# Will this change to a Trainium2 kernel pass its check?

The kernel runs 3 model parts in a row (tinystar, lstm, stablelm) on the 8 cores of one Trainium2 chip. It is written with Tile and Bass and kept as a source tree under src/, which a build step joins into one file. The check builds it, runs it in the instruction-level simulator with the race detector on, and compares the outputs with a reference. The source before the change passes.

## The change

~~~diff
--- a/src/common/order.py
+++ b/src/common/order.py
@@ -1,11 +1,11 @@
 from concourse import mybir
 from src.common.types import BANK_F32, F32, P
+SYNC = mybir.DependencyInfo(mybir.DependencyClass.Sync, mybir.DependencyReason.DATA)
 HAND = {mybir.EngineType.PE, mybir.EngineType.Activation, mybir.EngineType.DVE}
 def by_hand(tc, engines=HAND):
     return tc.manual_schedule(engines=engines)
 def after(tc, later, earlier, why):
-    sync = mybir.DependencyInfo(mybir.DependencyClass.Sync, mybir.DependencyReason.DATA)
-    tc.add_manual_dep(later.ins, earlier.ins.name, sync, reason=why)
+    tc.add_manual_dep(later.ins, earlier.ins.name, SYNC, reason=why)
 def keep_warm(env, bank, count):
     scratch = env.arena.bank(bank, [P, BANK_F32], F32, "warm")
     for _ in range(count):
--- a/src/common/stream.py
+++ b/src/common/stream.py
@@ -1,20 +1,28 @@
-RING = 8
+from src.common.order import SYNC
+RING, DEPTH = 2, 3
 class Stream:
     def __init__(self, env):
-        self.env, self.count = env, 0
-        self.ring = [env.tc.alloc_semaphore(f"stream{i}") for i in range(RING)]
-    def issue(self, loads, limit=None):
-        for n, (tile, parts) in enumerate(loads, 1):
-            sem = self.ring[self.count % RING]
+        self.env, self.count, self.gate = env, 0, None
+        self.ring = [[env.tc.alloc_semaphore(f"stream{i}_{j}") for j in range(DEPTH)] for i in range(RING)]
+    def hold(self, inst):
+        self.gate = inst
+    def issue(self, loads):
+        for tile, parts in loads:
+            pieces = [piece for part in parts for piece in cut(*part)]
+            sems = self.ring[self.count % RING][: len(pieces)]
             self.count += 1
-            with self.env.tc.tile_critical(done={(sem, 16 * sum(cuts for _, _, cuts in parts)): [tile]}):
-                for part, source, cuts in parts:
-                    size = part.shape[1] // cuts
-                    for i in range(cuts):
-                        at = slice(i * size, (i + 1) * size)
-                        self.env.nc.sync.dma_start(out=part[:, at], in_=source[:, at]).then_inc(sem, 16)
-            if n == limit:
-                return
+            done = {(sem, 16 * len(pieces[i::DEPTH])): [tile] for i, sem in enumerate(sems)}
+            with self.env.tc.tile_critical(done=done):
+                if self.gate is not None:
+                    self.env.tc.add_manual_dep(self.env.tc.active_crit_inst, self.gate.ins.name, SYNC, reason="stream hold")
+                    self.gate = None
+                for n, (out, source) in enumerate(pieces):
+                    if n >= DEPTH:
+                        self.env.nc.sync.wait_ge(sems[n % DEPTH], 16 * (n // DEPTH))
+                    self.env.nc.sync.dma_start(out=out, in_=source).then_inc(sems[n % DEPTH], 16)
+def cut(part, source, cuts):
+    size = part.shape[1] // cuts
+    return [(part[:, i * size : (i + 1) * size], source[:, i * size : (i + 1) * size]) for i in range(cuts)]
 def blocks(source):
     return source.rearrange("(k p) n -> p k n", p=128)
 
--- a/src/lstm/layer.py
+++ b/src/lstm/layer.py
@@ -34,10 +34,12 @@
         return lambda k: self.trail[:, k, (i - 1) * c.SEQS : i * c.SEQS]
     def open_pair(self, m):
         self.gates = Gates(self.env, self.w, m)
-    def drive(self, m):
-        self.gates.drive(self.x, range(4))
-    def step(self, i):
-        state = advance(self.env, self.gates.recur(i, self.state(i)), self.cell)
+    def drive(self, **which):
+        return self.gates.drive(self.x, **which)
+    def recur(self, i):
+        return self.gates.recur(i, self.state(i))
+    def step(self, i, gates=None):
+        state = advance(self.env, gates or self.recur(i), self.cell)
         self.env.exchange.gather(self.trail[:, :, i * c.SEQS : (i + 1) * c.SEQS], state[:])
     def whole(self, j, banks):
         return WholeBlock(self.env, self.w, j, banks)
--- a/src/lstm/step.py
+++ b/src/lstm/step.py
@@ -8,14 +8,20 @@
         for i, acc in enumerate(self.acc):
             env.nc.tensor.matmul(acc[:], lhsT=w.gates[:], rhs=w.pick[:, 2 * i : 2 * i + 2, :], start=True, stop=True)
     def add(self, out, lhs, rhs):
-        self.env.nc.tensor.matmul(out, lhsT=lhs, rhs=rhs, start=False, stop=True, skip_group_check=True)
-    def drive(self, x, gates):
-        for g in gates:
+        return self.env.nc.tensor.matmul(out, lhsT=lhs, rhs=rhs, start=False, stop=True, skip_group_check=True)
+    def drive(self, x, steps=2, first=0):
+        if steps == 2:
+            runs = [(x[h][:, slot : slot + n], slice(at * c.CHUNK, (at + n) * c.CHUNK)) for h, slot, n, at in c.runs(3 * self.pair, 3)]
+        else:
+            runs = []
+            for at, n in ((0, 64), (64, 32)) if not first else ((96, 32), (128, 64)):
+                (h, slot, _, _), off = c.runs(3 * self.pair + at // c.CHUNK, 1)[0], at % c.CHUNK
+                runs.append((x[h][:, slot : slot + 1, :, off : off + n], slice(at, at + n)))
+        for g in range(4):
             for k in range(c.KB):
-                for half, slot, n, before in c.runs(3 * self.pair, 3):
-                    cols = slice(before * c.CHUNK, (before + n) * c.CHUNK)
-                    src = x[half][:, slot : slot + n, k % c.X_BLOCKS, :]
-                    self.add(self.acc[g // 2][:, g % 2, cols], self.w.w_in[:, k, g, :], src)
+                for src, cols in runs:
+                    last = self.add(self.acc[g // 2][:, g % 2, cols], self.w.w_in[:, k, g, :], src[:, :, k % c.X_BLOCKS, :])
+        return last
     def recur(self, i, state):
         cols = slice((i % 2) * c.SEQS, (i % 2 + 1) * c.SEQS)
         for g in range(4):
--- a/src/schedule.py
+++ b/src/schedule.py
@@ -33,18 +33,21 @@
 def tokens(env, tiny, lstm, stable, ins, homes):
     w, stream = tiny.w, env.stream
     tiny.begin(ins)
-    for loads in (w[0].attention_loads, w[0].up_loads, w[0].down_loads, w[1].attention_loads):
+    stream.issue(w[0].query_loads())
+    stream.hold(tiny.project(0))
+    for loads in (w[0].out_loads, w[0].up_loads, w[0].down_loads, w[1].query_loads, w[1].out_loads):
         stream.issue(loads())
-    tiny.attention(0)
+    tiny.attend(0)
     lstm.begin()
     stable.begin()
     stream.issue(w[1].up_loads())
     tiny.mlp_up(0)
     stream.issue(w[1].down_loads())
     tiny.mlp_down(0)
+    stream.hold(tiny.project(1))
     stream.issue(lstm.w.gate_loads())
     stream.issue(lstm.w.out_loads())
-    tiny.attention(1)
+    tiny.attend(1)
     env.exchange.open(lstm.shared() + stable.shared() + homes, 14)
     stream.issue(stable.w.qkv_loads())
     tiny.mlp_up(1)
@@ -52,19 +55,19 @@
 def steps(env, tiny, lstm, stable, y0, y1, outs):
     nc = env.nc
     keys = stable.keys.turn()
-    def fill(chain, budget):
-        while budget > 0:
-            cost = next(chain, None) if chain else None
+    def run(chain, spare):
+        for cost in chain:
+            if cost is None:
+                break
             if cost == "keys":
-                for _ in keys:
-                    pass
-                continue
-            if cost is None:
-                chain = None
-                cost = next(keys, None)
+                turn(1e9)
+        turn(spare)
+    def turn(spare):
+        while spare > 0:
+            cost = next(keys, None)
             if cost is None:
                 return
-            budget -= cost
+            spare -= cost
     def store_x(x):
         nc.scalar.dma_start(out=outs[1][0:P, :], in_=x[:, 0:1024])
     with by_hand(env.tc):
@@ -75,27 +78,27 @@
         store_tokens(env, y0, outs[0])
         stable.open()
         lstm.open_pair(0)
-        lstm.drive(0)
-        env.nc.scalar.preload_act_table_set("exp_and_others")
-        lstm.step(0)
-        fill(None, GAP + 1.5)
+        first = lstm.recur(0)
+        nc.scalar.preload_act_table_set("exp_and_others")
+        env.stream.hold(lstm.drive(steps=1, first=0))
+        stable.keys.begin()
+        lstm.step(0, first)
+        lstm.drive(steps=1, first=1)
+        turn(2.5)
         lstm.step(1)
         block = lstm.whole(0, (4, 5))
         block.residual(lstm.x)
         chain = stable.chain(block, store_x, lstm.trail, outs[2])
         lstm.open_pair(1)
-        lstm.drive(1)
-        fill(None, 1.5)
+        lstm.drive()
         for i in range(2, lstm_config.STEPS):
             lstm.step(i)
             if i % 2 and i + 1 < lstm_config.STEPS:
                 lstm.open_pair((i + 1) // 2)
-                lstm.drive((i + 1) // 2)
-                fill(chain, GAP - 1.0)
-            else:
-                fill(chain, GAP + 1.0)
-        for _ in range(40):
-            fill(chain, 1.0)
+                lstm.drive()
+            run(chain, 1.8)
+        for _ in range(6):
+            run(chain, 0.0)
     finish_rows(env, lstm, y1, outs[1])
 def finish_rows(env, lstm, y1, out):
     nc, arena = env.nc, env.arena
--- a/src/stablelm/attend.py
+++ b/src/stablelm/attend.py
@@ -5,16 +5,17 @@
 def scores(env, qz, kts):
     nc, arena = env.nc, env.arena
     sc = arena.tile("s.sc", [P, 2, 2, c.SEQS], F32)
+    columns = qz[:].rearrange("p h r b -> p (h r) b")
     for n, bank in enumerate(RAW_BANKS):
-        raw = arena.bank(bank, [P, PER_BANK, 2, 8], F32, "raw")
+        raw = arena.bank(bank, [P, 2, 8, PER_BANK], F32, "raw")
         for i in range(PER_BANK):
             b = n * PER_BANK + i
             for blk in range(2):
                 lhs = kts[b // c.PER][:, b % c.PER, blk, :]
-                nc.tensor.matmul(raw[:, i, blk, :], lhsT=lhs, rhs=qz[:, b].rearrange("p h r -> p (h r)"), start=True, stop=True)
+                nc.tensor.matmul(raw[:, blk, :, i], lhsT=lhs, rhs=columns[:, :, b], start=True, stop=True)
             if i % 16 == 15:
                 yield 1.0
-        picked = raw[:].rearrange("p b k (h r) -> p h k r b", h=c.HEADS)
+        picked = raw[:].rearrange("p k (h r) b -> p h k r b", h=c.HEADS)
         seqs = slice(n * PER_BANK, (n + 1) * PER_BANK)
         for h in range(c.HEADS):
             rows = slice(32 * h, 32 * h + 32)
@@ -54,7 +55,6 @@
     return p, pnew
 def turn_weights(env, p, pz):
     nc = env.nc
-    to = pz[:].rearrange("p b k h r -> p h k r b")
     for k in range(2):
         turned = env.arena.bank(5 - k, [P, 2, P], BF16, "pt")
         for r in range(2):
@@ -62,18 +62,19 @@
         for h in range(c.HEADS):
             rows = slice(32 * h, 32 * h + 32)
             if k:
-                nc.scalar.copy(to[rows, h, k], turned[rows])
+                nc.scalar.copy(pz[rows, k, h], turned[rows])
             else:
-                nc.vector.tensor_copy(to[rows, h, k], turned[rows])
+                nc.vector.tensor_copy(pz[rows, k, h], turned[rows])
 def products(env, vs, pz):
     nc, out = env.nc, []
+    columns = pz[:].rearrange("p k h r b -> p k (h r) b")
     for n in range(2):
-        acc = env.arena.bank(6 + n, [P, 64, c.HEADS, 2], F32, "pv")
+        acc = env.arena.bank(6 + n, [P, 8, 64], F32, "pv")
         for i in range(64):
             b = 64 * n + i
             for blk in range(2):
                 v = vs[b // c.PER][:, b % c.PER, blk * P : (blk + 1) * P]
-                nc.tensor.matmul(acc[:, i], lhsT=v, rhs=pz[:, b, blk].rearrange("p h r -> p (h r)"), start=blk == 0, stop=blk == 1)
+                nc.tensor.matmul(acc[:, :, i], lhsT=v, rhs=columns[:, blk, :, b], start=blk == 0, stop=blk == 1)
             if i % 16 == 15:
                 yield 1.0
         out.append(acc)
@@ -94,7 +95,7 @@
     mix = arena.tile("s.mix", [P, 2, c.SEQS], BF16)
     for n, acc in enumerate(accs):
         seqs = slice(64 * n, 64 * n + 64)
-        by_head = acc[:].rearrange("p b h r -> p h r b")
+        by_head = acc[:].rearrange("p (h r) b -> p h r b", h=c.HEADS)
         nc.scalar.copy(odd[:, :, seqs], by_head[64:128, :, 1])
         nc.vector.tensor_add(half[:, :, seqs], half[:, :, seqs], by_head[0:64, :, 0])
         for par in range(2):
--- a/src/stablelm/layer.py
+++ b/src/stablelm/layer.py
@@ -13,7 +13,7 @@
     def begin(self):
         self.w.biases()
     def open(self):
-        self.qz = self.env.arena.tile("s.qz", [P, c.SEQS, c.HEADS, 2], BF16)
+        self.qz = self.env.arena.tile("s.qz", [P, c.HEADS, 2, c.SEQS], BF16)
         self.env.nc.gpsimd.memset(self.qz[:], 0.0)
     def chain(self, block, store_x, trail, out):
         env, nc, w = self.env, self.env.nc, self.w
@@ -43,7 +43,7 @@
         self.keys.limit = c.PIECES
         yield "keys"
         sc = yield from attend.scores(env, self.qz, self.keys.kt)
-        pz = env.arena.tile("s.pz", [P, c.SEQS, 2, c.HEADS, 2], BF16)
+        pz = env.arena.tile("s.pz", [P, 2, c.HEADS, 2, c.SEQS], BF16)
         nc.gpsimd.memset(pz[:], 0.0)
         self.load_values(vs, values, c.PIECES)
         env.stream.issue(w.out_loads())
--- a/src/stablelm/load.py
+++ b/src/stablelm/load.py
@@ -42,10 +42,11 @@
         load = cache_piece(self.env, self.past, f"s.k{i % c.KEY_RING}", i)
         self.raw[i] = load[0]
         self.env.stream.issue([load])
+    def begin(self):
+        for i in range(c.KEY_RING):
+            self.load(i)
     def turn(self):
         env, nc = self.env, self.env.nc
-        for i in range(c.KEY_RING):
-            self.load(i)
         for i in range(c.PIECES):
             while i >= self.limit:
                 yield None
@@ -55,7 +56,7 @@
                 for b in range(4):
                     for blk in range(2):
                         nc.tensor.transpose(turned[:, b, blk, :], self.raw[i][:, 4 * n + b, blk * P : (blk + 1) * P], env.consts.ident[:])
-                if n % 2:
+                if (i * (c.PER // 4) + n) % 3 == 2:
                     nc.scalar.copy(kt[:, 4 * n : 4 * n + 4], turned[:])
                 else:
                     nc.vector.tensor_copy(kt[:, 4 * n : 4 * n + 4], turned[:])
--- a/src/stablelm/qkv.py
+++ b/src/stablelm/qkv.py
@@ -61,7 +61,6 @@
     return dup
 def turn_queries(env, dup, qz):
     nc = env.nc
-    to = qz[:].rearrange("p b h r -> p r h b")
     for i in range(2):
         turned = env.arena.bank(BANKS[i], [P, 2, P], BF16, "qt")
         for h in range(2):
@@ -70,7 +69,7 @@
         for r in range(2):
             rows = slice(64 * r, 64 * r + 64)
             if i:
-                nc.scalar.copy(to[rows, r, heads], turned[rows])
+                nc.scalar.copy(qz[rows, heads, r], turned[rows])
             else:
-                nc.vector.tensor_copy(to[rows, r, heads], turned[rows])
+                nc.vector.tensor_copy(qz[rows, heads, r], turned[rows])
 
--- a/src/tinystar/config.py
+++ b/src/tinystar/config.py
@@ -12,6 +12,7 @@
 GROUP = 4
 GROUPS = HEADS // GROUP
 MASK_ROW, PEAK_ROW = 64, 96
-COL = dict(g_a=(0, KB, P), b_a=(12, KB, P), b_k=(24, 1, HEAD), b_v=(26, 1, HEAD), g_m=(28, KB, P), b_m=(40, KB, P), b_up=(52, HB, P))
+COL = dict(g_a=(0, KB, P), b_a=(12, KB, P), b_k=(24, 1, HEAD), b_v=(26, 1, HEAD), g_m=(0, KB, P), b_m=(12, KB, P), b_up=(24, HB, P))
+STACKS = ("g_a", "b_a", "b_k", "b_v"), ("g_m", "b_m", "b_up")
 ROW = dict(b_q=0, b_o=32, b_down=64)
 
--- a/src/tinystar/layer.py
+++ b/src/tinystar/layer.py
@@ -30,36 +30,43 @@
     def begin(self, ins):
         env = self.env
         self.x = load_tokens(env, ins["tinystar_x"])
+        env.biases = Biases(env, ins)
         query_rows(env, self.q)
-        env.biases = Biases(env, ins)
-        env.biases.turn()
+        self.masks = triangles(env)
         env.nc.gpsimd.memset(self.v[:, :, c.HEAD :], 1.0)
-        self.masks = triangles(env)
-        key_rows(env, self.kv, self.own)
-    def attention(self, l):
+    def project(self, l):
         env, w, x, q, own, raw = self.env, self.w[l], self.x, self.q, self.own, self.raw[l]
         with by_hand(env.tc):
-            keep_warm(env, 2, 12)
-            env.nc.gpsimd.memset(q[c.PEAK_ROW : c.PEAK_ROW + 1], 0.0)
+            keep_warm(env, 2, 16)
+            if not l:
+                env.biases.turn(0)
             h = norm(env, x, w, "g_a", "b_a")
             keys_values(env, w, h, own)
             env.exchange.gather(raw[:].rearrange("e r two t -> e r (two t)"), own[0 : c.HEAD].rearrange("e two t -> e (two t)"))
             queries(env, w, h, q)
+            env.nc.gpsimd.memset(q[c.PEAK_ROW : c.PEAK_ROW + 1], 0.0)
+            if not l:
+                key_rows(env, self.kv, own)
+                env.biases.turn(1)
             env.nc.scalar.preload_act_table_set("natural_log_exp_and_others")
-            out = env.arena.tile("t.mix", [P, c.KB, P], BF16)
-            att = Attention(env, q, self.kv, own, self.masks, self.v, out)
+            self.mixed = env.arena.tile("t.mix", [P, c.KB, P], BF16)
+            self.att = Attention(env, q, self.kv, own, self.masks, self.v, self.mixed)
             for g in range(c.GROUPS):
-                att.peak_own(g)
-            keep_warm(env, 6, 6)
+                self.att.peak_own(g)
+            keep_warm(env, 6, 10)
             for half in range(2):
-                env.nc.vector.tensor_copy(self.kv[0 : c.HEAD, 0, half], raw[:, :, 0, half * c.CHUNK : (half + 1) * c.CHUNK])
+                there = env.nc.vector.tensor_copy(self.kv[0 : c.HEAD, 0, half], raw[:, :, 0, half * c.CHUNK : (half + 1) * c.CHUNK])
             turn_values(env, raw, own, self.v)
-            att.run()
-            add_product(env, x, lambda b: out[:, b, :], lambda b, cols: w.o[:, b, cols], c.KB, env.biases.row("b_o", l))
+        return there
+    def attend(self, l):
+        env, w = self.env, self.w[l]
+        with by_hand(env.tc):
+            self.att.run()
+            add_product(env, self.x, lambda b: self.mixed[:, b, :], lambda b, cols: w.o[:, b, cols], c.KB, env.biases.row("b_o", l))
     def mlp_up(self, l):
         env, w = self.env, self.w[l]
         with by_hand(env.tc):
-            keep_warm(env, 5, 14)
+            keep_warm(env, 5, 16)
             h = norm(env, self.x, w, "g_m", "b_m")
             env.nc.scalar.preload_act_table_set("gelu_apprx_tanh_and_others")
             self.hid = env.arena.tile("t.hid", [P, c.HB, P], BF16)
--- a/src/tinystar/load.py
+++ b/src/tinystar/load.py
@@ -6,7 +6,7 @@
     raw = arena.tile("t.xin", [P, c.WIDTH], BF16)
     for i in range(2):
         rows = env.ds(env.pid * c.CHUNK + i * c.TOKENS // 2, c.CHUNK)
-        nc.scalar.dma_start(out=raw[i * c.CHUNK : (i + 1) * c.CHUNK, :], in_=x_in[rows, :])
+        nc.sync.dma_start(out=raw[i * c.CHUNK : (i + 1) * c.CHUNK, :], in_=x_in[rows, :])
     x = arena.tile("t.x", [P, c.WIDTH], F32)
     nc.vector.tensor_copy(x[:], raw[:])
     return x
@@ -14,22 +14,28 @@
     def __init__(self, env, ins):
         nc, arena, self.env = env.nc, env.arena, env
         get = lambda name: ins["tinystar_" + name]
-        self.stack = arena.tile("t.stack", [P, P], BF16)
-        nc.gpsimd.memset(self.stack[:], 0.0)
-        for name, (at, n, width) in c.COL.items():
-            rows = get(name).rearrange("l (n p) -> (l n) p", p=width)
-            nc.scalar.dma_start(out=self.stack[at : at + c.LAYERS * n, 0:width], in_=rows)
         self.rows = arena.tile("t.rows", [P, c.LAYERS, c.WIDTH], BF16)
-        for name, at in c.ROW.items():
-            nc.scalar.dma_start(out=self.rows[at : at + 1], in_=get(name).unsqueeze(0))
-        self.cols = arena.tile("t.cols", [P, P], F32)
-    def turn(self):
+        self.stacks, self.cols = [], []
+        for i, names in enumerate(c.STACKS):
+            stack = arena.tile(f"t.stack{i}", [P, P], BF16)
+            nc.gpsimd.memset(stack[:], 0.0)
+            for name in names:
+                at, n, width = c.COL[name]
+                rows = get(name).rearrange("l (n p) -> (l n) p", p=width)
+                nc.scalar.dma_start(out=stack[at : at + c.LAYERS * n, 0:width], in_=rows)
+            self.stacks.append(stack)
+            self.cols.append(arena.tile(f"t.cols{i}", [P, P], F32))
+            for name in ("b_q", "b_o") if i == 0 else ("b_down",):
+                at = c.ROW[name]
+                nc.scalar.dma_start(out=self.rows[at : at + 1], in_=get(name).unsqueeze(0))
+    def turn(self, i):
         turned = self.env.arena.bank(7, [P, P], BF16, "cols")
-        self.env.nc.tensor.transpose(turned[:], self.stack[:], self.env.consts.ident[:])
-        self.env.nc.vector.tensor_copy(self.cols[:], turned[:])
+        self.env.nc.tensor.transpose(turned[:], self.stacks[i][:], self.env.consts.ident[:])
+        self.env.nc.vector.tensor_copy(self.cols[i][:], turned[:])
     def col(self, name, l):
         at, n, width = c.COL[name]
-        return self.cols[0:width, at + l * n : at + (l + 1) * n]
+        cols = next(t for t, names in zip(self.cols, c.STACKS) if name in names)
+        return cols[0:width, at + l * n : at + (l + 1) * n]
     def row(self, name, l):
         at = slice(c.ROW[name], c.ROW[name] + 1)
         return self.rows[at, l], self.env.consts.ones[at]
@@ -37,24 +43,26 @@
     def __init__(self, env, ins, l):
         self.env, self.l = env, l
         self.source = lambda name: ins["tinystar_" + name][l]
-    def attention_loads(self):
+    def query_loads(self):
         arena, w, l = self.env.arena, self.source, self.l
         self.kv = arena.tile(f"t.wkv{l}", [P, 2, c.KB, c.HEAD], BF16)
         yield self.kv, [(self.kv[:, i], blocks(w(name)), 1) for i, name in enumerate(("w_k", "w_v"))]
         self.q = arena.tile(f"t.wq{l}", [P, c.KB, c.WIDTH], BF16)
-        yield self.q, [(self.q[:], blocks(w("w_q")), 6)]
+        yield self.q, [(self.q[:], blocks(w("w_q")), 3)]
+    def out_loads(self):
+        arena, w, l = self.env.arena, self.source, self.l
         self.o = arena.tile(f"t.wo{l}", [P, c.KB, c.WIDTH], BF16)
-        yield self.o, [(self.o[:], blocks(w("w_o")), 6)]
+        yield self.o, [(self.o[:], blocks(w("w_o")), 3)]
     def up_loads(self):
         self.up = []
         for i in range(c.PIECES):
             t = self.env.arena.tile(f"t.wup{self.l}.{i}", [P, c.HIDDEN], BF16)
             self.up.append(t)
-            yield t, [(t[:], self.source("w_up")[i * P : (i + 1) * P, :], 3)]
+            yield t, [(t[:], self.source("w_up")[i * P : (i + 1) * P, :], 2)]
     def down_loads(self):
         self.down, n = [], c.DOWN_BLOCKS * P
         for i in range(c.PIECES):
             t = self.env.arena.tile(f"t.wdown{self.l}.{i}", [P, c.DOWN_BLOCKS, c.WIDTH], BF16)
             self.down.append(t)
-            yield t, [(t[:], blocks(self.source("w_down")[i * n : (i + 1) * n, :]), 4)]
+            yield t, [(t[:], blocks(self.source("w_down")[i * n : (i + 1) * n, :]), 2)]
 
--- a/src/tinystar/plan.py
+++ b/src/tinystar/plan.py
@@ -19,8 +19,10 @@
         Region("t.raw0", 8 * 256 * 2, "begin", "t0.att"),
         Region("t.raw1", 8 * 256 * 2, "begin", "t1.att"),
         Region("t.rows", c.LAYERS * c.WIDTH * 2, "begin", "t1.down"),
-        Region("t.cols", 128 * 4, "begin", "t1.down"),
-        Region("t.stack", 128 * 2, "begin", "begin"),
+        Region("t.cols0", 128 * 4, "begin", "t1.down"),
+        Region("t.cols1", 128 * 4, "begin", "t1.down"),
+        Region("t.stack0", 128 * 2, "begin", "begin"),
+        Region("t.stack1", 128 * 2, "begin", "begin"),
         Region("t.out", c.WIDTH * 2, "hand", "early"),
     ]
     out += [Region(f"t.p{i}", 1024, "begin", "t1.att") for i in range(6)]
~~~

## Review

This listing asks which files src/ holds, so that the arena, the regions, the stream, the exchange and the callers of the changed functions can be located.

~~~text
$ wc -l src/*
    1 src/NAME
  206 src/build.py
   56 src/common/arena.py
   27 src/common/consts.py
   12 src/common/env.py
   33 src/common/exchange.py
   36 src/common/norm.py
   12 src/common/order.py
   19 src/common/stream.py
   10 src/common/types.py
   19 src/lstm/config.py
   48 src/lstm/layer.py
   45 src/lstm/load.py
   51 src/lstm/output.py
   25 src/lstm/plan.py
   40 src/lstm/step.py
   11 src/main.py
  122 src/schedule.py
  102 src/stablelm/attend.py
   14 src/stablelm/config.py
   76 src/stablelm/layer.py
   66 src/stablelm/load.py
   38 src/stablelm/plan.py
   75 src/stablelm/qkv.py
  139 src/tinystar/attend.py
   16 src/tinystar/config.py
   74 src/tinystar/layer.py
   59 src/tinystar/load.py
   39 src/tinystar/masks.py
   14 src/tinystar/mlp.py
   38 src/tinystar/plan.py
   38 src/tinystar/project.py
 1561 total
~~~

The listing showed 32 files, with src/common/arena.py and three plan.py files that likely place memory. This read asks how arena.py turns a region with a first and last phase into addresses, and when a region is released.

~~~text
$ cat -n src/common/arena.py | sed -n '1,56p'
1	import random
2	from dataclasses import dataclass
3	from src.common.types import BANK_BYTES
4	SBUF_BYTES = 182 * 1024
5	ALIGN = 64
6	TRIES = 20000
7	@dataclass(frozen=True)
8	class Region:
9	    name: str
10	    bytes: int
11	    first: str
12	    last: str
13	def first_fit(order):
14	    placed, where = [], {}
15	    for name, size, first, last in order:
16	        offset = 0
17	        for lo, hi in sorted((o, o + s) for o, s, b, e in placed if b <= last and first <= e):
18	            if offset + size <= lo:
19	                break
20	            offset = max(offset, hi)
21	        placed.append((offset, size, first, last))
22	        where[name] = offset
23	    return where, max(o + s for o, s, _, _ in placed)
24	def layout(regions, stages, limit):
25	    at = {s: n for n, s in enumerate(stages)}
26	    order = [(r.name, -(-r.bytes // ALIGN) * ALIGN, at[r.first], at[r.last]) for r in regions]
27	    assert len({r[0] for r in order}) == len(order), "arena: a region is listed twice"
28	    order.sort(key=lambda r: (-r[3], r[2], -r[1]))
29	    where, high = first_fit(order)
30	    rand = random.Random(0)
31	    for _ in range(TRIES):
32	        if high <= limit:
33	            return where
34	        other = order[:]
35	        other.insert(rand.randrange(len(other)), other.pop(rand.randrange(len(other))))
36	        there, top = first_fit(other)
37	        if top <= high:
38	            order, where, high = other, there, top
39	    raise ValueError(f"arena: the plan needs {high} bytes, {limit} are there")
40	class Arena:
41	    def __init__(self, tc, stack, regions, stages):
42	        self.tc, self.nc = tc, tc.nc
43	        self.regions = {r.name: r for r in regions}
44	        self.where = layout(regions, stages, SBUF_BYTES)
45	        self.sbuf = stack.enter_context(tc.sbuf_pool(name="arena", bufs=1))
46	        self.psum = stack.enter_context(tc.psum_pool(name="banks", bufs=1))
47	    def tile(self, name, shape, dtype):
48	        size = dtype_bytes(dtype)
49	        for n in shape[1:]:
50	            size *= n
51	        assert size <= self.regions[name].bytes, f"{name}: {size} bytes asked, {self.regions[name].bytes} planned"
52	        return self.sbuf.tile(list(shape), dtype, name=name.replace(".", "_"), tag=name, offset=self.where[name])
53	    def bank(self, first, shape, dtype, name="acc"):
54	        return self.psum.tile(list(shape), dtype, name=f"{name}_b{first}", tag=f"bank{first}", offset=first * BANK_BYTES)
55	def dtype_bytes(dtype):
56	    return {"bfloat16": 2, "float32": 4, "int32": 4, "uint32": 4}[str(dtype).split(".")[-1]]
~~~

arena.py lines 17 and 52 showed that offsets are fixed and that two regions may share bytes when their stage ranges do not meet; release is not shown there. Hazard one: t.stack0 and t.stack1 end at stage begin, but the change reads them in project. Which regions of plan.py start after begin, and which stages are used?

~~~text
$ cat -n src/tinystar/plan.py | sed -n '1,38p'
1	from src.common.arena import Region
2	from src.tinystar import config as c
3	def regions():
4	    out = [
5	        Region("t.x", c.WIDTH * 4, "begin", "t1.down"),
6	        Region("t.xin", c.WIDTH * 2, "begin", "t0.att"),
7	        Region("t.hat", c.WIDTH * 2, "begin", "t1.up"),
8	        Region("t.h", c.WIDTH * 2, "begin", "t1.up"),
9	        Region("t.q", c.HEADS * 128 * 2, "begin", "t1.att"),
10	        Region("t.own", 2 * 128 * 2, "begin", "t1.att"),
11	        Region("t.v", 10 * 128 * 2, "begin", "t1.att"),
12	        Region("t.mix", c.WIDTH * 2, "begin", "t1.att"),
13	        Region("t.hid", c.HIDDEN * 2, "t0.up", "t1.down"),
14	        Region("t.which", 16 * 64 * 4, "begin", "begin"),
15	        Region("t.inv0", 2048, "begin", "t1.att"),
16	        Region("t.inv1", 2048, "begin", "t1.att"),
17	        Region("t.tri", 2 * 64 * 2, "begin", "t1.att"),
18	        Region("t.kv", 8 * 128 * 2, "begin", "t1.att"),
19	        Region("t.raw0", 8 * 256 * 2, "begin", "t0.att"),
20	        Region("t.raw1", 8 * 256 * 2, "begin", "t1.att"),
21	        Region("t.rows", c.LAYERS * c.WIDTH * 2, "begin", "t1.down"),
22	        Region("t.cols", 128 * 4, "begin", "t1.down"),
23	        Region("t.stack", 128 * 2, "begin", "begin"),
24	        Region("t.out", c.WIDTH * 2, "hand", "early"),
25	    ]
26	    out += [Region(f"t.p{i}", 1024, "begin", "t1.att") for i in range(6)]
27	    att = [("begin", "t0.att"), ("begin", "t1.att")]
28	    up = [("begin", "t0.up"), ("t0.up", "t1.up")]
29	    down = [("begin", "t0.down"), ("t0.down", "t1.down")]
30	    for l in range(c.LAYERS):
31	        out += [
32	            Region(f"t.wq{l}", c.KB * c.WIDTH * 2, *att[l]),
33	            Region(f"t.wkv{l}", c.KB * 2 * c.HEAD * 2, *att[l]),
34	            Region(f"t.wo{l}", c.KB * c.WIDTH * 2, *att[l]),
35	        ]
36	        out += [Region(f"t.wup{l}.{i}", c.HIDDEN * 2, *up[l]) for i in range(c.PIECES)]
37	        out += [Region(f"t.wdown{l}.{i}", c.DOWN_BLOCKS * c.WIDTH * 2, *down[l]) for i in range(c.PIECES)]
38	    return out
~~~

This read is of the order of the program: where do tiny.begin, the stream and lstm.begin and stable.begin stand around the first attention, and in which order are the stages listed?

~~~text
$ cat -n src/schedule.py | sed -n '1,80p'
1	from contextlib import ExitStack
2	from src.common import consts
3	from src.common.arena import Arena
4	from src.common.env import Env
5	from src.common.exchange import Exchange
6	from src.common.order import by_hand
7	from src.common.stream import Stream
8	from src.common.types import BF16, P
9	from src.lstm import config as lstm_config
10	from src.lstm import plan as lstm_plan
11	from src.lstm.layer import Lstm
12	from src.stablelm import plan as stablelm_plan
13	from src.stablelm.layer import StableLm
14	from src.tinystar import plan as tinystar_plan
15	from src.tinystar.layer import TinyStar
16	STAGES = ["begin", "t0.att", "t0.up", "t0.down", "t1.att", "t1.up", "t1.down", "hand", "early", "scores", "values", "end"]
17	GAP = 3.0
18	def regions():
19	    return consts.regions() + tinystar_plan.regions() + lstm_plan.regions() + stablelm_plan.regions()
20	def run(tc, ins, outs):
21	    with ExitStack() as stack:
22	        env = Env(tc, stack, Arena(tc, stack, regions(), STAGES))
23	        env.consts = consts.Consts(env.arena)
24	        env.stream = Stream(env)
25	        tiny, lstm, stable = TinyStar(env, ins), Lstm(env, ins), StableLm(env, ins)
26	        y0 = tc.nc.dram_tensor("y0_rows", [P, 8, 768], BF16)[:, :, :]
27	        y1 = tc.nc.dram_tensor("y1_parts", [P, 8, 4 * P], BF16)[:, :, :]
28	        env.exchange = Exchange(env)
29	        env.exchange.open(tiny.shared(), 2)
30	        tokens(env, tiny, lstm, stable, ins, [y0, y1])
31	        steps(env, tiny, lstm, stable, y0, y1, outs)
32	        env.exchange.close()
33	def tokens(env, tiny, lstm, stable, ins, homes):
34	    w, stream = tiny.w, env.stream
35	    tiny.begin(ins)
36	    for loads in (w[0].attention_loads, w[0].up_loads, w[0].down_loads, w[1].attention_loads):
37	        stream.issue(loads())
38	    tiny.attention(0)
39	    lstm.begin()
40	    stable.begin()
41	    stream.issue(w[1].up_loads())
42	    tiny.mlp_up(0)
43	    stream.issue(w[1].down_loads())
44	    tiny.mlp_down(0)
45	    stream.issue(lstm.w.gate_loads())
46	    stream.issue(lstm.w.out_loads())
47	    tiny.attention(1)
48	    env.exchange.open(lstm.shared() + stable.shared() + homes, 14)
49	    stream.issue(stable.w.qkv_loads())
50	    tiny.mlp_up(1)
51	    tiny.mlp_down(1)
52	def steps(env, tiny, lstm, stable, y0, y1, outs):
53	    nc = env.nc
54	    keys = stable.keys.turn()
55	    def fill(chain, budget):
56	        while budget > 0:
57	            cost = next(chain, None) if chain else None
58	            if cost == "keys":
59	                for _ in keys:
60	                    pass
61	                continue
62	            if cost is None:
63	                chain = None
64	                cost = next(keys, None)
65	            if cost is None:
66	                return
67	            budget -= cost
68	    def store_x(x):
69	        nc.scalar.dma_start(out=outs[1][0:P, :], in_=x[:, 0:1024])
70	    with by_hand(env.tc):
71	        rows = tiny.result()
72	        lstm.take(rows)
73	        env.exchange.to_first(y0, rows[:])
74	        nc.scalar.dma_start(out=y0[:, 0, :], in_=rows[:])
75	        store_tokens(env, y0, outs[0])
76	        stable.open()
77	        lstm.open_pair(0)
78	        lstm.drive(0)
79	        env.nc.scalar.preload_act_table_set("exp_and_others")
80	        lstm.step(0)
~~~

plan.py lines 23 to 37 and schedule.py lines 35 to 41 gave the regions and order: tiles of later stages open after attention(0), so stack reads in project(0) seem to precede them; lstm and stable plans are unread. Hazards two to four: moved key_rows overwriting own, env.pid on the sync engine, six final run calls too few. Which lines decide these?

~~~text
$ grep -rnE 'pid|def ds|yield|_ROW|limit|def (key_rows|query_rows|queries|keys_values)|memset|own\[|nc\.sync|preload' src
src/tinystar/masks.py:8:    nc.gpsimd.memset(both[:], 0.0)
src/tinystar/masks.py:14:def query_rows(env, q):
src/tinystar/masks.py:20:    for i, start in enumerate((c.CHUNKS - env.pid, c.CHUNKS // 2 - env.pid)):
src/tinystar/masks.py:22:    nc.gpsimd.memset(q[c.MASK_ROW:P, :, :], 0.0)
src/tinystar/masks.py:24:        half = q[c.MASK_ROW : c.MASK_ROW + c.CHUNKS, :, i * c.CHUNK : (i + 1) * c.CHUNK]
src/tinystar/masks.py:26:def key_rows(env, kv, own):
src/tinystar/masks.py:29:    nc.gpsimd.memset(which[:], 1.0)
src/tinystar/masks.py:35:    nc.gpsimd.memset(kv[c.MASK_ROW : P, 0], 0.0)
src/tinystar/masks.py:36:    nc.vector.tensor_copy(kv[c.MASK_ROW : c.MASK_ROW + c.CHUNKS, 0], which[:])
src/tinystar/masks.py:37:    nc.gpsimd.memset(kv[c.PEAK_ROW : c.PEAK_ROW + 1, 0], 1.0)
src/tinystar/masks.py:38:    nc.gpsimd.memset(own[c.MASK_ROW : P, 0, :], 0.0)
src/tinystar/masks.py:39:    nc.gpsimd.memset(own[c.PEAK_ROW : c.PEAK_ROW + 1, 0, :], 1.0)
src/tinystar/config.py:14:MASK_ROW, PEAK_ROW = 64, 96
src/tinystar/layer.py:36:        env.nc.gpsimd.memset(self.v[:, :, c.HEAD :], 1.0)
src/tinystar/layer.py:43:            env.nc.gpsimd.memset(q[c.PEAK_ROW : c.PEAK_ROW + 1], 0.0)
src/tinystar/layer.py:46:            env.exchange.gather(raw[:].rearrange("e r two t -> e r (two t)"), own[0 : c.HEAD].rearrange("e two t -> e (two t)"))
src/tinystar/layer.py:48:            env.nc.scalar.preload_act_table_set("natural_log_exp_and_others")
src/tinystar/layer.py:64:            env.nc.scalar.preload_act_table_set("gelu_apprx_tanh_and_others")
src/tinystar/mlp.py:14:    add_product(env, x, lambda b: hid[:, b, :], lambda b, cols: w.down[b // c.DOWN_BLOCKS][:, b % c.DOWN_BLOCKS, cols], c.HB, env.biases.row("b_down", w.l))
src/tinystar/project.py:3:def keys_values(env, w, h, own):
src/tinystar/project.py:11:            nc.vector.tensor_scalar_add(own[0 : c.HEAD, i, :], acc[:], bias)
src/tinystar/project.py:13:            nc.scalar.activation(own[0 : c.HEAD, i, :], acc[:], ACT.Identity, bias=bias)
src/tinystar/project.py:14:def queries(env, w, h, q):
src/tinystar/plan.py:37:        out += [Region(f"t.wdown{l}.{i}", c.DOWN_BLOCKS * c.WIDTH * 2, *down[l]) for i in range(c.PIECES)]
src/tinystar/attend.py:15:        nc.tensor.transpose(turned[LO, 8 + i, :], own[0 : c.HEAD, 1, HALVES[i]], eye)
src/tinystar/attend.py:33:                on_top(nc, acc[part, i, :], q[:, g * c.GROUP + i, part], own[:, 0, part])
src/tinystar/attend.py:58:        nc, at = self.nc, slice(c.PEAK_ROW, c.PEAK_ROW + 1)
src/tinystar/attend.py:64:        nc, k, own = self.nc, self.kv[:, 0], self.own[:, 0]
src/tinystar/attend.py:76:                on_top(nc, acc[:, half], own[:, part], q[:, :, part])
src/tinystar/load.py:8:        rows = env.ds(env.pid * c.CHUNK + i * c.TOKENS // 2, c.CHUNK)
src/tinystar/load.py:18:        nc.gpsimd.memset(self.stack[:], 0.0)
src/tinystar/load.py:43:        yield self.kv, [(self.kv[:, i], blocks(w(name)), 1) for i, name in enumerate(("w_k", "w_v"))]
src/tinystar/load.py:45:        yield self.q, [(self.q[:], blocks(w("w_q")), 6)]
src/tinystar/load.py:47:        yield self.o, [(self.o[:], blocks(w("w_o")), 6)]
src/tinystar/load.py:53:            yield t, [(t[:], self.source("w_up")[i * P : (i + 1) * P, :], 3)]
src/tinystar/load.py:59:            yield t, [(t[:], blocks(self.source("w_down")[i * n : (i + 1) * n, :]), 4)]
src/schedule.py:79:        env.nc.scalar.preload_act_table_set("exp_and_others")
src/schedule.py:118:    nc.sync.dma_start(out=out[5 * P : 6 * P, :], in_=rows[:])
src/common/arena.py:24:def layout(regions, stages, limit):
src/common/arena.py:32:        if high <= limit:
(91 lines in all)
~~~

This read asks where the chain of stable yields None, and how many pauses lie between its start and the last output, since the new run ignores the costs.

~~~text
$ cat -n src/stablelm/layer.py | sed -n '1,76p'
1	from src.common.types import BF16, F32, P
2	from src.stablelm import config as c
3	from src.stablelm import attend, qkv
4	from src.stablelm.load import Keys, Weights, cache_piece
5	class StableLm:
6	    def __init__(self, env, ins):
7	        self.env, self.ins, self.w = env, ins, Weights(env, ins)
8	        self.ys = env.nc.dram_tensor("ys", [P, 8, c.SHARD], BF16)[:, :, :]
9	        self.keys = Keys(env, ins["stablelm_k_past"])
10	    def shared(self):
11	        self.all = self.env.arena.tile("s.all", [P, 8, 2, c.SEQS], BF16)
12	        return [self.all[:], self.ys]
13	    def begin(self):
14	        self.w.biases()
15	    def open(self):
16	        self.qz = self.env.arena.tile("s.qz", [P, c.SEQS, c.HEADS, 2], BF16)
17	        self.env.nc.gpsimd.memset(self.qz[:], 0.0)
18	    def chain(self, block, store_x, trail, out):
19	        env, nc, w = self.env, self.env.nc, self.w
20	        x = env.arena.tile("s.x", [P, c.WIDTH], BF16)
21	        for half in range(2):
22	            for k in range(0, 8, 4):
23	                block.trail(half, range(k, k + 4), trail)
24	                yield 1.1
25	            block.store(half, x)
26	        store_x(x)
27	        nc.gpsimd.tensor_copy(x[:, c.HALF :], x[:, 0 : c.HALF])
28	        res = env.arena.tile("s.res", [P, c.SHARD], BF16)
29	        nc.scalar.dma_start(out=res[:], in_=x[:, env.ds(env.pid * c.SHARD, c.SHARD)])
30	        hat = qkv.norm_rows(env, x)
31	        yield None
32	        h = qkv.norm_turned(env, w, hat)
33	        yield None
34	        qk, val = yield from qkv.project(env, w, h)
35	        qkv.rotate(env, w, qk)
36	        dup = qkv.double_queries(env, qk)
37	        snew = qkv.new_scores(env, qk)
38	        values = iter(range(c.PIECES))
39	        vs = []
40	        self.load_values(vs, values, c.EARLY_VALUES)
41	        yield None
42	        qkv.turn_queries(env, dup, self.qz)
43	        self.keys.limit = c.PIECES
44	        yield "keys"
45	        sc = yield from attend.scores(env, self.qz, self.keys.kt)
46	        pz = env.arena.tile("s.pz", [P, c.SEQS, 2, c.HEADS, 2], BF16)
47	        nc.gpsimd.memset(pz[:], 0.0)
48	        self.load_values(vs, values, c.PIECES)
49	        env.stream.issue(w.out_loads())
50	        s = attend.turn_scores(env, sc)
51	        p, pnew = attend.softmax(env, s, snew)
52	        yield None
53	        attend.turn_weights(env, p, pz)
54	        half = attend.new_values(env, pnew, val)
55	        yield None
56	        accs = yield from attend.products(env, vs, pz)
57	        mix = attend.combine(env, accs, half)
58	        env.exchange.gather(self.all[:].rearrange("p r k b -> p r (k b)"), mix[:].rearrange("p k b -> p (k b)"))
59	        yield None
60	        acc = env.arena.bank(5, [P, c.SHARD], F32, "y")
61	        for k in range(c.KB):
62	            nc.tensor.matmul(acc[:], lhsT=self.all[:, k // 2, k % 2, :], rhs=w.o[:, k, :], start=k == 0, stop=k == c.KB - 1)
63	        y = env.arena.tile("s.y", [P, c.SHARD], BF16)
64	        nc.vector.tensor_add(y[:], acc[:], res[:])
65	        yield 2.0
66	        nc.scalar.dma_start(out=self.ys[:, 0, :], in_=y[:])
67	        env.exchange.to_first(self.ys, y[:])
68	        env.exchange.store(out, self.ys.rearrange("b r n -> b (r n)"))
69	    def load_values(self, vs, order, count):
70	        for _ in range(count):
71	            i = next(order, None)
72	            if i is None:
73	                return
74	            load = cache_piece(self.env, self.ins["stablelm_v_past"], f"s.v{i}", i)
75	            vs.append(load[0])
76	            self.env.stream.issue([load])
~~~

masks.py lines 35 to 39 keep key_rows at rows 64 to 127 while project.py lines 11 to 13 write rows 0 to 63, so that order is safe. stablelm/layer.py showed six yield None lines. Hazard five: lstm and stable regions opened earlier than their stage. Which regions, step count and further pauses are there, and where is pid set?

~~~text
$ grep -rnE 'Region\(f?"[ls]\.|STEPS|KEY_RING|EARLY|yield None|PIECES =|PER =|pid =|ds =|RAW_BANKS =|, "(early|scores|values|end)"' src
src/tinystar/config.py:10:PIECES = 6
src/tinystar/project.py:24:        heads = q[0 : c.HEAD, i * 2 * pairs : (i + 1) * 2 * pairs, :].rearrange("e (j two) t -> e two j t", two=2)
src/tinystar/plan.py:24:        Region("t.out", c.WIDTH * 2, "hand", "early"),
src/schedule.py:16:STAGES = ["begin", "t0.att", "t0.up", "t0.down", "t1.att", "t1.up", "t1.down", "hand", "early", "scores", "values", "end"]
src/schedule.py:89:        for i in range(2, lstm_config.STEPS):
src/schedule.py:91:            if i % 2 and i + 1 < lstm_config.STEPS:
src/common/consts.py:6:        Region("const.ident", P * 2, "begin", "end"),
src/common/consts.py:7:        Region("const.ident32", P * 4, "begin", "end"),
src/common/consts.py:8:        Region("const.ones", P * 2, "begin", "end"),
src/common/consts.py:9:        Region("const.power", 4, "begin", "end"),
src/common/consts.py:10:        Region("const.wide", BANK_F32 * 2, "begin", "end"),
src/common/env.py:5:        self.pid = tc.nc.partition_id()
src/common/exchange.py:20:        self.env.nc.sync.dma_start(out=out, in_=src, cond=self.env.pid == 0)
src/lstm/config.py:2:STEPS, SEQS, HIDDEN = 8, 96, 1024
src/lstm/config.py:3:ROWS = STEPS * SEQS
src/lstm/plan.py:6:        Region("l.win", c.KB * 512 * 2, "t1.att", "values"),
src/lstm/plan.py:7:        Region("l.wback", c.KB * 512 * 2, "t1.att", "values"),
src/lstm/plan.py:8:        Region("l.wo", c.KB * c.HIDDEN * 2, "t1.att", "end"),
src/lstm/plan.py:9:        Region("l.rows", c.HIDDEN * 2, "begin", "end"),
src/lstm/plan.py:10:        Region("l.gates", 128 * 2, "begin", "values"),
src/lstm/plan.py:11:        Region("l.pick", 4 * c.PAIR * 2, "begin", "values"),
src/lstm/plan.py:12:        Region("l.h0raw", c.HIDDEN * 2, "begin", "begin"),
src/lstm/plan.py:13:        Region("l.h0", c.KB * c.SEQS * 2, "begin", "early"),
src/lstm/plan.py:14:        Region("l.c0raw", 128 * 2, "begin", "begin"),
src/lstm/plan.py:15:        Region("l.cell", c.SEQS * 4, "begin", "end"),
src/lstm/plan.py:16:        Region("l.xown", 2 * c.X_BLOCKS * c.CHUNK * 2, "hand", "hand"),
src/lstm/plan.py:17:        Region("l.x0", x, "t1.up", "end"),
src/lstm/plan.py:18:        Region("l.x1", x, "t1.up", "end"),
src/lstm/plan.py:19:        Region("l.trail", c.KB * c.ROWS * 2, "t1.up", "end"),
src/lstm/plan.py:20:        Region("l.slice", c.SLOTS * 128 * 2, "values", "end"),
src/lstm/plan.py:21:        Region("l.part", 4 * 128 * 2, "values", "end"),
src/lstm/plan.py:22:        Region("l.wos", c.KB * 128 * 2, "values", "end"),
src/lstm/plan.py:23:        Region("l.bos", 128 * 2, "begin", "end"),
src/lstm/plan.py:24:        Region("l.last", c.HIDDEN * 2, "values", "end"),
src/stablelm/config.py:10:PIECES = 16
src/stablelm/config.py:11:PER = SEQS // PIECES
src/stablelm/config.py:12:KEY_RING = 4
src/stablelm/config.py:14:EARLY_VALUES = 4
src/stablelm/layer.py:31:        yield None
src/stablelm/layer.py:33:        yield None
(82 lines in all)
~~~

This search asks how tile_critical treats done counts and the semaphores in them on reuse: whether a count is relative or cleared, and who waits for it.

~~~text
$ grep -rnE 'def tile_critical|active_crit_inst|done_sem|done:|done=|done\b.*(sem|clear|reset)' lib/concourse
(library or docs, not printed)
~~~

config.py lines 2 and 10 to 14 gave 8 steps, 16 pieces, a ring of 4; lstm/plan.py keeps x0, x1 and trail to end, and env.py line 5 sets pid globally. The search pointed to tile_rust.pyi line 849. How are done counts treated when loads two issues apart share semaphores?

~~~text
$ cat -n lib/concourse/tile_rust.pyi | sed -n '845,924p'
(library or docs, not printed)
~~~

This read asks which stable regions begin at early, scores or values, and so which bytes may be shared with tiles whose last use moved.

~~~text
$ cat -n src/stablelm/plan.py | sed -n '1,38p'
1	from src.common.arena import Region
2	from src.stablelm import config as c
3	def regions():
4	    piece = c.PER * 256 * 2
5	    out = [
6	        Region("s.wqkv", c.KB * 3 * c.SHARD * 2, "t1.up", "early"),
7	        Region("s.wo", c.KB * c.SHARD * 2, "values", "end"),
8	        Region("s.rows", 3 * c.SHARD * 2, "begin", "early"),
9	        Region("s.stack", 128 * 2, "begin", "begin"),
10	        Region("s.cols", 32 * 4, "begin", "early"),
11	        Region("s.turn", 2 * c.TURN * 4, "begin", "early"),
12	        Region("s.x", c.WIDTH * 2, "early", "end"),
13	        Region("s.hat", c.HALF * 2, "early", "early"),
14	        Region("s.h", c.KB * c.SEQS * 2, "early", "early"),
15	        Region("s.qk", 2 * c.SHARD * 4, "early", "early"),
16	        Region("s.prod", c.SHARD * 4, "early", "early"),
17	        Region("s.by0", 2 * 128 * 4, "early", "early"),
18	        Region("s.by1", 2 * 128 * 4, "early", "early"),
19	        Region("s.val", c.SHARD * 4, "early", "values"),
20	        Region("s.qdup", 2 * c.SHARD * 2, "early", "early"),
21	        Region("s.qz", c.SEQS * 8 * 2, "hand", "scores"),
22	        Region("s.pz", c.SEQS * 16 * 2, "scores", "values"),
23	        Region("s.sc", c.RES * c.SEQS * 4, "scores", "scores"),
24	        Region("s.e", c.RES * c.SEQS * 4, "scores", "values"),
25	        Region("s.p", c.RES * c.SEQS * 2, "scores", "values"),
26	        Region("s.new", c.SHARD * 4, "values", "values"),
27	        Region("s.half", c.HEADS * c.SEQS * 4, "values", "values"),
28	        Region("s.odd", c.HEADS * c.SEQS * 4, "values", "values"),
29	        Region("s.mix", 2 * c.SEQS * 2, "values", "values"),
30	        Region("s.all", 16 * c.SEQS * 2, "t1.up", "end"),
31	        Region("s.y", c.SHARD * 2, "values", "end"),
32	        Region("s.res", c.SHARD * 2, "early", "end"),
33	    ]
34	    out += [Region(f"s.k{i}", piece, "t1.down", "scores") for i in range(c.KEY_RING)]
35	    since = lambda i: next(stage for stage, n in c.KEYS_BY if i < n)
36	    out += [Region(f"s.kt{i}", piece, since(i), "scores") for i in range(c.PIECES)]
37	    out += [Region(f"s.v{i}", piece, "scores" if i < c.EARLY_VALUES else "values", "values") for i in range(c.PIECES)]
38	    return out
~~~

The stub gave only the signature, so the meaning of done stays unknown. stablelm/plan.py lines 8 to 37 with lstm/plan.py lines 6 to 24 show no region starting at end, so win and wback cannot be reused before step 7. What do the pages say of done= counts, manual dependencies and waits inside a section?

~~~text
$ grep -rnE 'done=|`done|tile_critical|add_manual_dep' docs
(library or docs, not printed)
~~~

The search pointed to 02-tile.md lines 118 to 182; they say that a done value counts from section entry and that sections may share a semaphore. Hazard six: body waits at 16 times n//3 on semaphores reused two loads later. Do these lines say what a second section waits for and what a body wait counts from?

~~~text
$ cat -n docs/trainium-docs/programming-models/02-tile.md | sed -n '118,182p'
(library or docs, not printed)
~~~

02-tile.md lines 147 and 157 answered it: values count from section entry, the entry count is added to the body's own wait_ge, and an increment waits for the previous section's count. The shared stream semaphores are therefore safe. Still unread: the gather body, qkv.py pauses, KEYS_BY and issue callers that might pass limit. Does the changed kernel pass?

## Verdict

1. The change splits stream semaphores into two sets of three, gates loads on instructions, moves bias and mask work, splits the first drive, transposes qz and pz, and replaces the cost budget.
2. Semaphores: a section reuses a set two loads later. For a listed semaphore, Tile adds the entry count to the body's own wait_ge, and an increment of the section waits for the full count of the section before it (02-tile.md line 157). Each done value equals 16 times the pieces on its semaphore. Closed.
3. Stacks: t.stack0 and t.stack1 are planned for begin and read in project(0). The arena tiles of project(0) and of the loads issued before it start at begin, so arena.py line 17 keeps them apart. Closed.
4. key_rows now follows keys_values. It writes own rows from 64 (masks.py 38, 39); keys_values writes rows below HEAD (project.py 11, 13). Likely safe, with HEAD at most 64.
5. The chain advances faster, but l.win and l.wback last to values, and no listed region starts at end. Closed.
6. Pauses: six yield None in stablelm/layer.py against twelve run calls (six steps, six final). qkv.project may add some; likely enough.
7. Holds: each gating instruction needs loads issued before the gate; exchange.py line 20 issues a DMA on sync under the condition pid == 0. The gather body is unread, so a blocked queue stays open, weighed as unlikely.
8. The added SBUF is 768 bytes; the total was not fully summed, so it is open but likely fits. The heaviest risk, step 2, is closed.

Forecast: passes.

## The check

~~~text
tile_stack_tinystar_lstm_stablelm.py: 30 modules, 1424 lines
Relative error of output 0 in the simulator: 4.519e-03
Relative error of output 1 in the simulator: 4.793e-03
Relative error of output 2 in the simulator: 5.906e-03
1 passed
~~~

## What the pass rests on

The verdict's answer held: the kernel passed with output errors of 4.519e-03, 4.793e-03 and 5.906e-03. The stream now spreads one tile's pieces over up to three semaphores, each listed in done with the tile. If the tile stays listed only under the first semaphore, with all counts kept, does the check fail, and with which message?

In src/common/stream.py the done dict lists the tile under every semaphore of its load, so a reader waits for all pieces. The patch keeps each semaphore and count but lists the tile only under the first. For t.wkv0 the w_k piece is on the first semaphore and the w_v piece on the second, so the matmuls should wait only for w_k and can read w_v bytes while their DMA is in flight. The race detector should then report a data race, or the simulator a read of unwritten bytes.

~~~diff
--- a/src/common/stream.py
+++ b/src/common/stream.py
@@ -11,7 +11,7 @@
             pieces = [piece for part in parts for piece in cut(*part)]
             sems = self.ring[self.count % RING][: len(pieces)]
             self.count += 1
-            done = {(sem, 16 * len(pieces[i::DEPTH])): [tile] for i, sem in enumerate(sems)}
+            done = {(sem, 16 * len(pieces[i::DEPTH])): [tile] if i == 0 else [] for i, sem in enumerate(sems)}
             with self.env.tc.tile_critical(done=done):
                 if self.gate is not None:
                     self.env.tc.add_manual_dep(self.env.tc.active_crit_inst, self.gate.ins.name, SYNC, reason="stream hold")
~~~

The check should fail in the simulated run, most likely with RaceCondition between a stream DMA write of a weight tile and a PE matmul that reads it; the build itself likely succeeds.

~~~text
tile_stack_tinystar_lstm_stablelm.py: 30 modules, 1424 lines
E   concourse.bass_interp.WorkerRaceCondition: Worker process crashed during simulation: 1 (exit code 1), 2 (exit code 1), 3 (exit code 1), 4 (exit code 1), 5 (exit code 1), 6 (exit code 1), 7 (exit code 1), 8 (exit code 1)
E   Worker 1 raised bass_rust.RaceCondition: Single-core race (core 0)
E   READ(t_wkv0_173) without proper synchronization with prior op WRITE(t_wkv0_173) that updates stream0_1 to 16, but this READ only waited on stream0_1 >= 0. The prior op is SDMA packets on HWDGE queue of SP (qSPDynamicHW) engines 0,1,2,3,4,5,6,7,8,9,10,11,12,13,14,15 (#3 on engine 0).
E   Prior Instruction I-177 :  SP DMACopy out=[dt.bfloat16@t_wkv0_173_set+384:[[768, 128], [64, 6], [1, 64]]] in=[dt.bfloat16@tinystar_w_v_set:[[64, 128], [8192, 6], [1, 64]]] queue=qSPDynamicHW mode=Copy oob_is_err=True cce_op=AluOpType.bypass single_packet=False ant_dge_precooked=True  update:S[stream0_1]+=16 layer=timed_kernel
E   Current Instruction I-5540 :  PE Ldweights in=[dt.bfloat16@t_wkv0_173_set+384:[[768, 128], [1, 64]]] tile_size=(128, 64) tile_position=(0, 0)  layer=timed_kernel
E   Prior WRITE AP: PhysicalAccessPattern(ap=[[768, 128], [64, 6], [1, 64]], offset=384, dtype=dt.bfloat16, dynamic_ap_info=None, memref='t_wkv0_173', memsetref='t_wkv0_173_set', shape_register=None, bass_ap=None)
E   Current READ AP: PhysicalAccessPattern(ap=[[768, 128], [1, 64]], offset=384, dtype=dt.bfloat16, dynamic_ap_info=None, memref='t_wkv0_173', memsetref='t_wkv0_173_set', shape_register=None, bass_ap=None)
E   Shadow view of prior WRITE:16
E   Shadow view of current READ:108
E   Prior Instruction Traceback:
E     File "test_sim_stack_tinystar_lstm_stablelm.py", line 1161, in test_tile_stack_tinystar_lstm_stablelm
E       _rtest()
E     File "test_sim_stack_tinystar_lstm_stablelm.py", line 867, in test_tile_stack_tinystar_lstm_stablelm
E       _ret = tile_stack_tinystar_lstm_stablelm_kernel(tc, ins, outs)
E     File "src/main.py:11, in tile_stack_tinystar_lstm_stablelm_kernel
E       schedule__run(tc, {n: whole(t) for n, t in ins.items()}, [whole(t) for t in outs])
E     File "src/schedule.py:30, in schedule__run
E       schedule__tokens(env, tiny, lstm, stable, ins, [y0, y1])
E     File "src/schedule.py:36, in schedule__tokens
E       stream.issue(w[0].query_loads())
E     File "src/common/stream.py:22, in issue
E       self.env.nc.sync.dma_start(out=out, in_=source).then_inc(sems[n % common_stream__DEPTH], 16)
E   Current Instruction Traceback:
E     File "test_sim_stack_tinystar_lstm_stablelm.py", line 1161, in test_tile_stack_tinystar_lstm_stablelm
E       _rtest()
E     File "test_sim_stack_tinystar_lstm_stablelm.py", line 867, in test_tile_stack_tinystar_lstm_stablelm
E       _ret = tile_stack_tinystar_lstm_stablelm_kernel(tc, ins, outs)
E     File "src/main.py:11, in tile_stack_tinystar_lstm_stablelm_kernel
E       schedule__run(tc, {n: whole(t) for n, t in ins.items()}, [whole(t) for t in outs])
E     File "src/schedule.py:30, in schedule__run
E       schedule__tokens(env, tiny, lstm, stable, ins, [y0, y1])
E     File "src/schedule.py:37, in schedule__tokens
E       stream.hold(tiny.project(0))
E     File "src/tinystar/layer.py:44, in project
E       tinystar_project__keys_values(env, w, h, own)
E     File "src/tinystar/project.py:8, in tinystar_project__keys_values
E       nc.tensor.matmul(acc[:], lhsT=w.kv[:, i, k, :], rhs=h[:, k, :], start=k == 0, stop=k == tinystar_config__KB - 1)
E   caused by RuntimeError: in instruction I-5540: OpDebugInfo(OpDebugInfoData { op_name: None, tensorizer_id: None, filename: Some("tile_stack_tinystar_lstm_stablelm.py"), lineno: Some(1053), bass_funcname: Some("tinystar_project__keys_values"), kernel_name: Some("test_tile_stack_tinystar_lstm_stablelm:timed_kernel"), 
E   (The other workers' errors are in this exception's `raised`, and on stderr.)
1 failed
~~~

## Why

In src/common/stream.py the change spreads the pieces of a load over up to three semaphores, and done lists the tile under each of them, at 16 times the pieces on its semaphore. For t.wkv0 the w_v piece adds 16 to stream0_1. With the tile listed only under the first semaphore, the run ended in RaceCondition: a PE Ldweights read t_wkv0_173 at offset 384, written by the w_v DMA on the SP queue, having waited only for stream0_1 >= 0. With the full listing the kernel passed. The runs do not isolate the holds, the moved bias and mask work, the new layouts or the memory plan. In these runs, loads whose done listed the tile under each semaphore of its pieces passed, and leaving it off the later semaphores raced.

Read before the verdict: src/common/arena.py:1-56, src/tinystar/plan.py:1-38, src/schedule.py:1-80, src/stablelm/layer.py:1-76, lib/concourse/tile_rust.pyi:845-924, src/stablelm/plan.py:1-38, docs/trainium-docs/programming-models/02-tile.md:118-182.
